# Will this change to a Trainium2 kernel pass its check?

The kernel runs 3 model parts in a row (pythia, gemma, granited) on the 8 cores of one Trainium2 chip. It is written with Tile and Bass and kept as a source tree under src/, which a build step joins into one file. The check builds it, runs it in the instruction-level simulator with the race detector on, and compares the outputs with a reference. The source before the change passes.

## The change

~~~diff
--- a/src/common/stream.py
+++ b/src/common/stream.py
@@ -17,20 +17,20 @@
         self.ring.rotate(-n)
         return lanes
     @contextmanager
-    def section(self, name, before_dma=lambda: None):
+    def section(self, name):
         done = {}
         with self.tc.tile_critical(name=name, done=done) as section:
-            yield Section(self, done, section, before_dma)
+            yield Section(self, done, section)
         self.seen.append(section)
-    def follow(self, owner, loads, holds=None):
-        return LoadList(self, owner, loads, holds)
+    def follow(self, owner, loads):
+        return LoadList(self, owner, loads)
     def load(self, queue, out, in_):
         self.seen.append(queue.dma_start(out=out, in_=in_).ins)
     def hold_section(self, section, inst, why):
         behind(self.tc, section, inst.ins, why)
 class Section:
-    def __init__(self, stream, done, critical, before_dma):
-        self.stream, self.done, self.critical, self.before_dma = stream, done, critical, before_dma
+    def __init__(self, stream, done, critical):
+        self.stream, self.done, self.critical = stream, done, critical
         self.count, self.paced, self.turn = {}, None, 0
     def issue(self, load):
         sp, last = self.stream.nc.sync, {}
@@ -44,7 +44,6 @@
             if load.pace:
                 lane = self.paced[self.turn % load.pace]
                 self.turn += 1
-            self.before_dma()
             if load.pace and lane in self.count:
                 sp.wait_ge(lane, self.count[lane])
             sp.dma_start(out=out, in_=in_).then_inc(lane, 16)
@@ -53,35 +52,30 @@
             self.done.setdefault((lane, count), []).extend(load.tiles)
         return last
 class LoadList:
-    def __init__(self, stream, owner, loads, holds):
-        self.stream, self.owner, self.loads, self.holds = stream, owner, iter(loads), holds or {}
-        self.signals = stream.tc.alloc_semaphore(f"{owner}_signals") if holds else None
-        self.tiles, self.last_dma = {}, {}
-        self.queued = self.issued = self.given = self.newest_used = 0
+    def __init__(self, stream, owner, loads):
+        self.stream, self.owner, self.loads = stream, owner, iter(loads)
+        self.tiles, self.bursts = {}, 0
+        self.signals, self.given = None, 0
+    def issue(self, name, loads, signals=0):
+        with self.stream.section(f"{self.owner}_{name}") as section:
+            if signals:
+                self.stream.nc.sync.wait_ge(self.signals, signals)
+            for load in loads:
+                section.issue(load)
+        self.tiles.update((load.key, load.tiles[0]) for load in loads)
+        return section.critical
     def until(self, key):
         loads = []
         while not loads or loads[-1].key != key:
-            load = next(self.loads)
-            loads.append(load)
-            self.queued += len(load.moves)
-            self.tiles[load.key], self.last_dma[load.key] = load.tiles[0], self.queued - 1
-        name = key if isinstance(key, str) else "_".join(map(str, key))
-        with self.stream.section(f"{self.owner}_{name}", self.hold_next) as section:
-            for load in loads:
-                section.issue(load)
-        return section.critical
-    def __getitem__(self, key):
-        self.newest_used = max(self.newest_used, self.last_dma[key])
-        return self.tiles[key]
-    def hold_next(self):
-        if self.issued in self.holds:
-            self.stream.nc.sync.wait_ge(self.signals, self.holds[self.issued])
-        self.issued += 1
+            loads.append(next(self.loads))
+        return self.issue(key if isinstance(key, str) else "_".join(map(str, key)), loads)
+    def burst(self, n):
+        self.bursts += 1
+        self.issue(f"burst{self.bursts}", [next(self.loads) for _ in range(n)], self.given)
     def signal(self, engine):
-        if not self.holds:
-            return
+        self.signals = self.signals or self.stream.tc.alloc_semaphore(f"{self.owner}_signals")
         engine.nop().then_inc(self.signals, 1)
         self.given += 1
-        for dma, signals in self.holds.items():
-            assert signals != self.given or dma > self.newest_used, (dma, signals)
+    def __getitem__(self, key):
+        return self.tiles[key]
 
--- a/src/gemma/plan.py
+++ b/src/gemma/plan.py
@@ -13,7 +13,7 @@
     "kv_all": area(161.5, 4, "p_out", "g_mid"),
     "x_rows": area(165.5, 2.25, "p_out", "g_mid"),
     "tables": area(167.75, 4, "p_out", "g_mid"),
-    "sums": area(171.75, 2.75, "p_out", "r0d"),
+    "sums": area(171.75, 2.75, "p_out", "r2b"),
     "w_gu0": area(0, 27, "g_attn", "g_mid"),
     "recv_o": area(27, 18, "g_attn", "g_mid"),
     "part_o": area(45, 9, "g_attn", "g_mid"),
@@ -25,24 +25,24 @@
     "act": area(145.5, 2, "g_attn", "g_up"),
     "a_work": area(174.5, 14, "g_attn", "g_mid"),
     "q_work": area(188.5, 8.5, "g_attn", "g_mid"),
-    "small": area(198.5, 8.25, "g_attn", "r0d"),
-    "hid0": area(152.5, 4.5, "g_mid", "r0a"),
-    "hid1": area(157, 4.5, "g_mid", "r0c"),
+    "small": area(198.5, 8.25, "g_attn", "r2b"),
+    "hid0": area(152.5, 4.5, "g_mid", "r0b"),
+    "hid1": area(157, 4.5, "g_mid", "r1d"),
     "w_gu1": area(77.5, 27, "g_up"),
     "w_gu2": area(27, 27, "g_up"),
-    "w_down0": area(0, 13.5, "g_up", "r0c"),
-    "w_down1": area(13.5, 13.5, "g_up", "r0c"),
-    "w_down2": area(104.5, 13.5, "g_up", "r0c"),
-    "recv": area(54, 18, "g_down", "r0d"),
-    "part": area(27, 9, "g_down", "r0d"),
-    "o_mine": area(169.5, 2.25, "g_down", "r0d"),
-    "work": area(144.5, 3, "g_down", "r0d"),
+    "w_down0": area(0, 13.5, "g_up", "r1d"),
+    "w_down1": area(13.5, 13.5, "g_up", "r1d"),
+    "w_down2": area(104.5, 13.5, "g_up", "r1d"),
+    "recv": area(54, 18, "g_down", "r2b"),
+    "part": area(27, 9, "g_down", "r2b"),
+    "o_mine": area(169.5, 2.25, "g_down", "r2b"),
+    "work": area(144.5, 3, "g_down", "r2b"),
     "acc": banks(0, 4, "p_out", "g_down"),
     "turned": banks(4, 2, "p_out", "g_down"),
     "short": banks(6, 2, "p_out", "g_down"),
-    "acc_beside": banks(0, 2, "r0a", "r0d"),
-    "turned_beside": banks(2, 1, "r0a", "r0d"),
-    "short_beside": banks(3, 1, "r0a", "r0d"),
+    "acc_beside": banks(0, 2, "r0a", "r2b"),
+    "turned_beside": banks(2, 1, "r0a", "r2b"),
+    "short_beside": banks(3, 1, "r0a", "r2b"),
 }
 SCRATCH = {
     "q_work": {"junk": 1, "by_cos": 1, "by_sin": 1, "rotated": 4},
--- a/src/gemma/stage_down.py
+++ b/src/gemma/stage_down.py
@@ -50,7 +50,7 @@
     L.exchange.settle()
     L.open_window("end", first.tile)
     L.y = [first] + [Output(L, L.t[f"recv{c}"]) for c in range(NCH - 1)]
-SCRIPT = "D00 D01 D02 X00 D03 D04 D05 X01 D06 D07 X02 D10 D11 D12 X10 D13 S0 D14 N0 F0"
+SCRIPT = "D00 D01 D02 X00 D03 D04 D05 X01 D06 D07 X02 D10 D11 D12 X10 S0 D13 N0 F0"
 def table(L):
     step = lambda do: lambda *numbers: do(L, *numbers)
     return {
--- a/src/granited/layer.py
+++ b/src/granited/layer.py
@@ -2,18 +2,17 @@
 from src.common.names import ALU, F32, P
 from src.common.program import Layer
 from src.granited.config import B
-from src.granited.loads import HOLDS, LAST_OF, all_loads
+from src.granited.loads import all_loads
 from src.granited.plan import WINDOWS
 from src.granited.tables import Tables
 class Granited(Layer):
     def __init__(self, program):
         super().__init__(program, "granited", WINDOWS)
-        self.beside = "_beside"
     def psum(self):
-        return self.ring("products" + self.beside, [P, 512], F32)
+        return self.ring("products", [P, 512], F32)
     def gather(self, name, src, key=None, pattern=GATHER):
-        window = self.first if name in WINDOWS["first"].buffers else self.rest
-        window.gather(self.t[name][:], src, pattern, key)
+        window = next(w for w, spec in WINDOWS.items() if name in spec.buffers)
+        getattr(self, window).gather(self.t[name][:], src, pattern, key)
         return self.t[name]
     def source(self, tag, shape, dtype, align=32):
         self.exchange.settle_key(tag)
@@ -21,14 +20,11 @@
     def weight(self, l, tag, slot):
         n = {"q": 4, "v": 8, "o": 8, "d": 2}[tag]
         return self.w[l, f"{tag}{slot // n}"][:, slot % n]
-    def load(self, stage):
-        self.w.until(LAST_OF[stage])
     def load_early(self):
-        self.w = self.stream.follow("granited", all_loads(self), HOLDS)
-        self.load("g_up")
+        self.w = self.stream.follow("granited", all_loads(self))
+        self.w.until((0, "gu2"))
     def build_early(self):
-        self.load("g_down")
-        self.open_window("first")
+        self.open_window("gathers0")
         self.tables = Tables(self)
 def x_tile(xa, j):
     return xa[:, j // 2, B * (j % 2) : B * (j % 2) + B]
--- a/src/granited/loads.py
+++ b/src/granited/loads.py
@@ -3,9 +3,7 @@
 from src.common.weights import stacked
 from src.granited.config import LAYERS
 from src.granited.plan import PAGES, pages
-PACE = {(0, "k0"): 8, (0, "o0"): 7, (2, "kv"): 6}
-HOLDS = {}
-LAST_OF = {stage: [(l, key) for l, key, _ in pages(stage)][-1] for stage in PAGES}
+PACE = {(0, "k0"): 8, (0, "gu3"): 3}
 def layer_loads(ins, l):
     rows = {
         n: ins[n][l].rearrange("(r q t) n -> q r (t n)", r=8, t=4 if n == "w_down" else 2)
@@ -17,19 +15,20 @@
     k = ins["k_past"][l].rearrange("(i b) o (h s) e -> (b h) i (o s e)", i=2, h=8)
     v = ins["v_past"][l].rearrange("(w c) o (h s) e -> (c h) w (o s e)", c=2, h=64)
     o = stacked(ins["w_o"][l])
-    loads = {"kv": ((2, 8, 128), [(0, rows["w_k"]), (1, rows["w_v"])])}
+    loads = {"kv": ((2, 8, 128), [((0,), rows["w_k"]), ((1,), rows["w_v"])])}
     def cut(name, src, tiles, n, m, width):
         for i in range(tiles):
             part = src[:, n * i : n * (i + 1)]
             slices = [slice(a, a + m) for a in range(0, n, m)]
-            loads[f"{name}{i}"] = (n, width), [(s, part[:, s]) for s in slices]
-    cut("k", k, 2, 1, 1, 2048)
+            loads[f"{name}{i}"] = (n, width), [((s,), part[:, s]) for s in slices]
+    for n in range(2):
+        loads[f"k{n}"] = (1, 2048), [((slice(0, 1), c), k[:, n : n + 1, c]) for c in (slice(0, 1024), slice(1024, 2048))]
     cut("q", rows["w_q"], 2, 4, 2 if l else 4, 512)
     cut("v", v, 2, 8, 4 if l else 8, 256)
     cut("o", o, 2, 8, 4 if l else 8, 256)
     cut("d", rows["w_down"], 4, 2, 1, 1024)
     for n in range(8):
-        loads[f"gu{n}"] = (2, 1, 1024), [(m, rows[w][:, n : n + 1]) for m, w in ((0, "w_gate"), (1, "w_up"))]
+        loads[f"gu{n}"] = (2, 1, 1024), [((m,), rows[w][:, n : n + 1]) for m, w in ((0, "w_gate"), (1, "w_up"))]
     return loads
 def all_loads(L):
     pace, loads = None, [layer_loads(L.ins, l) for l in range(LAYERS)]
@@ -38,5 +37,5 @@
             pace = PACE.get((l, key)) or pace
             shape, moves = loads[l][key]
             t = L.place(f"{key}_{l}", [P, *shape], BF16)
-            yield Load((l, key), t, [(t[:, where], src) for where, src in moves], pace)
+            yield Load((l, key), t, [(t[(slice(None), *where)], src) for where, src in moves], pace)
 
--- a/src/granited/plan.py
+++ b/src/granited/plan.py
@@ -5,31 +5,28 @@
 AREAS = {
     "gathered0": area(76, 5, "g_down", "r1a"),
     "squares0": area(101.75, 0.5, "g_down", "r1a"),
-    "gathered1": area(54, 13, "r1a", "r2d"),
-    "squares1": area(67, 0.75, "r1a", "r2d"),
+    "gathered1": area(147.5, 5, "r1a", "r2a"),
+    "squares1": area(152.5, 0.5, "r1a", "r2a"),
+    "gathered2": area(0, 8, "r2a", "r2d"),
+    "squares2": area(8, 0.25, "r2a", "r2d"),
     "table32": area(103, 0.75, "g_down", "r2d"),
     "consts": area(138, 6.5, "g_down", "r2d"),
-    "kt0": area(85.5, 8.25, "r0a", "r2b"),
-    "kt1": area(147.5, 8.25, "r0c", "r1b"),
+    "kt": area(85.5, 8.25, "r0a", "r2b"),
     "small": area(36, 9, "r0a", "r2d"),
-    "products_beside": banks(4, 4, "r0a", "r0d"),
-    "keys_beside": banks(4, 4, "r0a", "r0d"),
-    "products": banks(0, 4, "r1a", "r2d"),
-    "keys": banks(4, 4, "r1a", "r2d"),
+    "products": banks(4, 4, "r0a", "r2d"),
+    "keys": banks(4, 4, "r0a", "r2d"),
 }
 PAGES = {
     "g_up": {0: "k0 147.5 k1 72 kv 118 q0 122 q1 161.5 v0 165.5 v1 174.5 o0 178.5 o1 182.5 gu0 186.5 gu1 190.5 gu2 194.5"},
     "g_down": {0: "gu3 45 gu4 49 gu5 93.75 gu6 97.75 gu7 126 d0 130 d1 134"},
-    "r0b": {0: "d2 72 d3 118", 1: "k0 122 k1 161.5 kv 81"},
-    "r0c": {1: "q0 165.5 q1 174.5 v0 178.5 v1 182.5"},
-    "r0d": {1: "o0 186.5 o1 190.5 gu0 194.5 gu1 45 gu2 49 gu3 93.75 gu4 97.75 gu5 126"},
-    "r1a": {
-        1: "gu6 130 gu7 134 d0 72 d1 118 d2 0 d3 4",
-        2: "k0 8 k1 12 kv 16 q0 20 q1 104.5 v0 108.5 v1 112.5 o0 27 o1 31 gu0 68 gu1 198.5 gu2 202.5 gu3 157 gu4 122 "
-           "gu5 161.5 gu6 169.5",
-    },
-    "r1b": {2: "gu7 81 d0 165.5 d1 174.5"},
-    "r1c": {2: "d2 178.5 d3 182.5"},
+    "r0b": {0: "d2 147.5 d3 72", 1: "k0 118 k1 122 kv 161.5 q0 81"},
+    "r0c": {1: "q1 165.5 v0 174.5 v1 178.5 o0 182.5"},
+    "r0d": {1: "o1 186.5 gu0 190.5 gu1 194.5 gu2 45 gu3 49 gu4 93.75 gu5 97.75 gu6 126"},
+    "r1a": {1: "gu7 130 d0 134 d1 72 d2 118 d3 122", 2: "k0 153"},
+    "r1b": {2: "k1 161.5 kv 81 q0 165.5"},
+    "r1c": {2: "q1 174.5 v0 178.5 v1 182.5 o0 186.5"},
+    "r1d": {2: "o1 190.5 gu0 194.5 gu1 45 gu2 49 gu3 93.75 gu4 97.75 gu5 126 gu6 130"},
+    "r2a": {2: "gu7 12 d0 16 d1 20 d2 104.5 d3 108.5"},
 }
 LAST_USE = {"k": "a", "kv": "a", "q": "a", "v": "b", "o": "b", "gu": "c", "d": "d"}
 def pages(stage):
@@ -45,10 +42,10 @@
         yield name, (gathered, [P, CORES, 4 * B if name.startswith("hid") else 2 * B])
         if name.startswith("x"):
             yield f"{name}_ss", (squares, [CORES, 2 * B])
-FIRST = dict(buffers("mix0 xm0 hid0 xa1", "gathered0", "squares0"))
-REST = {
-    **dict(buffers("mix1 xm1 hid1 xa2 mix2 xm2 hid2", "gathered1", "squares1")),
-    "last": ("gathered1", [B, CORES, 256]),
-}
-WINDOWS = {"first": Spec(FIRST, len(FIRST), counted=True), "rest": Spec(REST, len(REST))}
+WINDOWS = {}
+for n, names in enumerate(("mix0 xm0 hid0 xa1", "mix1 xm1 hid1 xa2", "mix2 xm2 hid2")):
+    found = dict(buffers(names, f"gathered{n}", f"squares{n}"))
+    if n == 2:
+        found["last"] = ("gathered2", [B, CORES, 256])
+    WINDOWS[f"gathers{n}"] = Spec(found, len(found), counted=True)
 
--- a/src/granited/project.py
+++ b/src/granited/project.py
@@ -3,13 +3,13 @@
 from src.common.pe import accumulate, copy_halves, grouped, product, transposes
 from src.granited.config import B, D, E, EPS, KTW, KV
 from src.granited.layer import pick_rows, x_tile
-def alloc_keys(L, l):
-    L.kt = L.place(f"kt{l % 2}", [128, 16, KTW], BF16)
+def alloc_keys(L):
+    L.kt = L.place("kt", [128, 16, KTW], BF16)
 def prep_keys(L, l, group):
     nc = L.nc
     dst = L.kt[:, :, 0:KV].rearrange("p b (h s) -> p b h s", s=32)
     for half, copy in ((0, nc.scalar.copy), (1, nc.vector.tensor_copy)):
-        ps = L.ring("keys" + L.beside, [128, 4, 16, 8], BF16)
+        ps = L.ring("keys", [128, 4, 16, 8], BF16)
         first = 8 * group + 4 * half
         transposes(nc, [
             (
--- a/src/granited/stage_decoder.py
+++ b/src/granited/stage_decoder.py
@@ -9,18 +9,17 @@
 from src.granited.residual import Residual, first_x, sum_squares
 LN_EXP, TANH = "natural_log_exp_and_others", "exp_and_others"
 ORDERS = (
-    "keys0 keys1 keys2 keys3 rope first kv q score Y0 r0b load soft D15 X11 turn mix tanh D16 D17 X12 D20 input "
-    "D21 out D22 D23 S1 N1 F1 X20 r0c load D24 gate_up D25 D26 ahead D27 X21 D30 D31 next0 D32 D33 X30 S2 N2 F2 "
-    "D34 D35 D36 D37 X31 r0d load Y1 down send next1 next2 next3 S3 N3 F3",
-    "r1a E Y2 Y3 rest load kv q r1b load score soft turn mix tanh out r1c load gate_up ahead next0 r1d down send "
-    "next1 next2 next3",
-    "r2a kv q r2b score soft turn mix tanh out r2c gate_up r2d down",
+    "signal L7 keys0 keys1 keys2 keys3 rope D14 first kv q score Y0 r0b soft D15 X11 turn mix L3 tanh D16 D17 X12 input "
+    "out L3 r0c D20 D21 S1 N1 F1 gate_up L4 r0d D22 D23 X20 D24 down ahead send L8 D25 next0 next1 next2 next3",
+    "r1a open1 kv q score r1b soft D26 turn mix L3 tanh D27 X21 D30 Y1 out L3 r1c D31 D32 gate_up L4 r1d D33 X30 D34 "
+    "S2 N2 F2 down ahead send L8 D35 D36 next0 next1 next2 next3 D37 X31 Y2",
+    "r2a open2 kv q score r2b soft turn mix L5 tanh S3 N3 F3 E out L3 r2c gate_up r2d down Y3",
 )
 def begin(L, y):
     L.arena.enter("r0a")
     L.tables.take_selections()
     L.nc.scalar.preload_act_table_set(LN_EXP)
-    alloc_keys(L, 0)
+    alloc_keys(L)
     L.tables.take_x(y)
     L.residual = Residual(L)
 def load_input(L):
@@ -32,25 +31,22 @@
 def send(L, l):
     L.xa, rows = L.residual.send(f"xa{l + 1}", L.y)
     L.sum_squares = lambda: sum_squares(L, rows)
-def ahead(L, l):
-    alloc_keys(L, l + 1)
+def ahead(L):
+    alloc_keys(L)
     L.nc.scalar.preload_act_table_set(LN_EXP)
-def enter(L, stage):
-    L.arena.enter(stage)
-    if stage == "r1a":
-        L.beside = ""
 def run(L, beside):
     for l in range(LAYERS):
+        stages = {f"r{l}{part}": (lambda stage: lambda: L.arena.enter(stage))(f"r{l}{part}") for part in "abcd"}
         run_script(ORDERS[l], {
-            **{f"r{l}{part}": (lambda stage: lambda: enter(L, stage))(f"r{l}{part}") for part in "abcd"},
-            "load": lambda: L.load(L.arena.stage),
+            **stages, **beside, "L": lambda n: L.w.burst(n), "signal": lambda: L.w.signal(L.nc.vector),
+            "open": lambda n: L.open_window(f"gathers{n}"),
             "keys": lambda n: prep_keys(L, l, n), "next": lambda n: prep_keys(L, l + 1, n),
-            "rope": lambda: L.tables.rope(L.psum()), "first": lambda: first_x(L), "rest": lambda: L.open_window("rest"),
+            "rope": lambda: L.tables.rope(L.psum()), "first": lambda: first_x(L),
             "kv": lambda: project_kv(L, l), "q": lambda: project_q(L, l), "score": lambda: scores(L, l),
             "soft": lambda: softmax(L, l), "turn": lambda: turn(L, l), "mix": lambda: mix(L, l),
             "tanh": lambda: L.nc.scalar.preload_act_table_set(TANH), "input": lambda: load_input(L),
-            "out": lambda: out(L, l), "gate_up": lambda: gate_up(L, l), "ahead": lambda: ahead(L, l),
-            "down": lambda: down(L, l), "send": lambda: send(L, l), **(beside if l < 2 else {}),
+            "out": lambda: out(L, l), "gate_up": lambda: gate_up(L, l), "ahead": lambda: ahead(L),
+            "down": lambda: down(L, l), "send": lambda: send(L, l),
         }, nc=L.nc)
     see_all(L.tc, L.nc.sync, [*L.stream.seen, *L.exchange.seen])
     finish(L, L.residual.last(L.y))
@@ -63,4 +59,5 @@
         copy_in_turn(nc, t + 1)(o[:, :, t], ps[:])
     y = Output(L, L.gather("last", o[:].rearrange("b q t -> b (q t)"), "o"))
     y.store(slice(None), y.tile[:].rearrange("b r n -> b (r n)"), by_all=True, queue=nc.scalar)
+    L.exchange.settle()
 
~~~

## Review

The change rewrites the load stream, the stage plans and the script orders. The first question is which files make up src/ and where the changed stream, plan and stage files lie.

~~~text
$ wc -l src/*
     1 src/NAME
   206 src/build.py
    90 src/common/arena.py
    10 src/common/attention.py
    76 src/common/columns.py
    28 src/common/consts.py
   106 src/common/exchange.py
    20 src/common/handover.py
    17 src/common/names.py
    41 src/common/norms.py
    25 src/common/order.py
    31 src/common/pe.py
    51 src/common/program.py
    21 src/common/relay.py
    38 src/common/rows.py
    86 src/common/stream.py
    12 src/common/sums.py
    21 src/common/weights.py
    53 src/gemma/attention.py
    28 src/gemma/config.py
    31 src/gemma/layer.py
    68 src/gemma/loads.py
    93 src/gemma/oproj.py
    65 src/gemma/plan.py
    65 src/gemma/qkv.py
    44 src/gemma/stage_attention.py
    62 src/gemma/stage_down.py
    66 src/gemma/stage_up.py
    27 src/gemma/tables.py
    73 src/granited/attend.py
    22 src/granited/config.py
    39 src/granited/layer.py
    41 src/granited/loads.py
    43 src/granited/mlp.py
    53 src/granited/plan.py
    72 src/granited/project.py
    83 src/granited/residual.py
    65 src/granited/stage_decoder.py
    84 src/granited/tables.py
    15 src/main.py
    69 src/pythia/attention.py
    32 src/pythia/config.py
    46 src/pythia/loads.py
    33 src/pythia/mlp.py
    52 src/pythia/norm.py
    43 src/pythia/plan.py
    24 src/pythia/qkv.py
    32 src/pythia/stage_attention.py
    90 src/pythia/stage_norm.py
    49 src/pythia/stage_out.py
    43 src/pythia/tables.py
    49 src/schedule.py
  2634 total
~~~

The listing shows 52 files, with the stream in src/common/stream.py, 86 lines. How do Section.issue and LoadList order DMAs, lanes and waits in the unchanged source?

~~~text
$ cat -n src/common/stream.py | sed -n '1,80p'
1	from collections import deque
2	from contextlib import contextmanager
3	from src.common.order import behind
4	LANES = 16
5	PACED = 8
6	class Load:
7	    def __init__(self, key, tiles, moves, pace=0):
8	        self.key, self.moves, self.pace = key, moves, pace
9	        self.tiles = tiles if isinstance(tiles, list) else [tiles]
10	class Stream:
11	    def __init__(self, tc):
12	        self.tc, self.nc = tc, tc.nc
13	        self.ring = deque(tc.alloc_semaphore(f"lane{n}") for n in range(LANES))
14	        self.seen = []
15	    def take(self, n):
16	        lanes = [self.ring[i] for i in range(n)]
17	        self.ring.rotate(-n)
18	        return lanes
19	    @contextmanager
20	    def section(self, name, before_dma=lambda: None):
21	        done = {}
22	        with self.tc.tile_critical(name=name, done=done) as section:
23	            yield Section(self, done, section, before_dma)
24	        self.seen.append(section)
25	    def follow(self, owner, loads, holds=None):
26	        return LoadList(self, owner, loads, holds)
27	    def load(self, queue, out, in_):
28	        self.seen.append(queue.dma_start(out=out, in_=in_).ins)
29	    def hold_section(self, section, inst, why):
30	        behind(self.tc, section, inst.ins, why)
31	class Section:
32	    def __init__(self, stream, done, critical, before_dma):
33	        self.stream, self.done, self.critical, self.before_dma = stream, done, critical, before_dma
34	        self.count, self.paced, self.turn = {}, None, 0
35	    def issue(self, load):
36	        sp, last = self.stream.nc.sync, {}
37	        if load.pace:
38	            self.paced = self.paced or self.stream.take(PACED)
39	        else:
40	            (lane,) = self.stream.take(1)
41	            if lane in self.count:
42	                sp.wait_ge(lane, self.count[lane])
43	        for out, in_ in load.moves:
44	            if load.pace:
45	                lane = self.paced[self.turn % load.pace]
46	                self.turn += 1
47	            self.before_dma()
48	            if load.pace and lane in self.count:
49	                sp.wait_ge(lane, self.count[lane])
50	            sp.dma_start(out=out, in_=in_).then_inc(lane, 16)
51	            self.count[lane] = last[lane] = self.count.get(lane, 0) + 16
52	        for lane, count in last.items():
53	            self.done.setdefault((lane, count), []).extend(load.tiles)
54	        return last
55	class LoadList:
56	    def __init__(self, stream, owner, loads, holds):
57	        self.stream, self.owner, self.loads, self.holds = stream, owner, iter(loads), holds or {}
58	        self.signals = stream.tc.alloc_semaphore(f"{owner}_signals") if holds else None
59	        self.tiles, self.last_dma = {}, {}
60	        self.queued = self.issued = self.given = self.newest_used = 0
61	    def until(self, key):
62	        loads = []
63	        while not loads or loads[-1].key != key:
64	            load = next(self.loads)
65	            loads.append(load)
66	            self.queued += len(load.moves)
67	            self.tiles[load.key], self.last_dma[load.key] = load.tiles[0], self.queued - 1
68	        name = key if isinstance(key, str) else "_".join(map(str, key))
69	        with self.stream.section(f"{self.owner}_{name}", self.hold_next) as section:
70	            for load in loads:
71	                section.issue(load)
72	        return section.critical
73	    def __getitem__(self, key):
74	        self.newest_used = max(self.newest_used, self.last_dma[key])
75	        return self.tiles[key]
76	    def hold_next(self):
77	        if self.issued in self.holds:
78	            self.stream.nc.sync.wait_ge(self.signals, self.holds[self.issued])
79	        self.issued += 1
80	    def signal(self, engine):
~~~

The listing shows src/common/arena.py with 90 lines. How does the arena place areas?

~~~text
$ cat -n src/common/arena.py | sed -n '1,80p'
1	from itertools import combinations
2	from typing import NamedTuple
3	import concourse.bass as bass
4	from src.common.names import F32, P, size_of
5	KB = 1024
6	SBUF_BYTES = 831 * 256
7	BANK = 2048
8	PSUM_BYTES = 8 * BANK
9	DMA_ALIGN = 256
10	class Area(NamedTuple):
11	    start: int
12	    size: int
13	    first: str
14	    last: str
15	    banks: bool = False
16	    def meets(self, other):
17	        return self.start < other.start + other.size and other.start < self.start + self.size
18	def area(start_kb, size_kb, first, last=None):
19	    return Area(int(start_kb * KB), int(size_kb * KB), first, last or first)
20	def banks(start, count, first, last=None):
21	    return Area(start * BANK, count * BANK, first, last or first, banks=True)
22	class Arena:
23	    def __init__(self, tc, stages, plans):
24	        self.tc, self.order = tc, {stage: n for n, stage in enumerate(stages)}
25	        self.areas = {(owner, name): a for owner, plan in plans.items() for name, a in plan.items()}
26	        self.now, self.stage = 0, stages[0]
27	        self.check()
28	    def check(self):
29	        for who, a in self.areas.items():
30	            assert a.start + a.size <= (PSUM_BYTES if a.banks else SBUF_BYTES), f"area {who} ends too high"
31	        sbuf = {who: a for who, a in self.areas.items() if not a.banks}
32	        for (x, a), (y, b) in combinations(sbuf.items(), 2):
33	            together = self.order[a.first] <= self.order[b.last] and self.order[b.first] <= self.order[a.last]
34	            assert not (together and a.meets(b)), (
35	                f"areas {x} and {y} are live together and share bytes; free then: "
36	                + str(self.free(max(a.first, b.first, key=self.order.get)))
37	            )
38	    def free(self, stage):
39	        n, at, gaps = self.order[stage], 0, []
40	        live = [a for a in self.areas.values() if not a.banks and self.order[a.first] <= n <= self.order[a.last]]
41	        for a in sorted(live) + [Area(SBUF_BYTES, 0, stage, stage)]:
42	            if a.start > at:
43	                gaps.append((at / KB, (a.start - at) / KB))
44	            at = max(at, a.start + a.size)
45	        return gaps
46	    def __enter__(self):
47	        self._sb = self.tc.tile_pool(name="arena", bufs=1)
48	        self._ps = self.tc.tile_pool(name="banks", bufs=1, space=bass.MemoryType.PSUM)
49	        self.sb, self.ps = self._sb.__enter__(), self._ps.__enter__()
50	        return self
51	    def __exit__(self, *args):
52	        self._ps.__exit__(*args)
53	        self._sb.__exit__(*args)
54	    def enter(self, stage):
55	        assert self.order[stage] >= self.now, stage
56	        self.now, self.stage = self.order[stage], stage
57	    def tile(self, owner, name, shape, dtype, at, bufs):
58	        a = self.areas[owner, name]
59	        assert self.order[a.first] <= self.now <= self.order[a.last], f"{owner}'s area {name} is not live"
60	        slot = -(-size_of(shape, dtype) // BANK) * BANK if a.banks else size_of(shape, dtype)
61	        assert at + bufs * slot <= a.size, f"{owner}'s area {name} is too small"
62	        place = f"{owner}_{name}_{at}"
63	        pool = self.ps if a.banks else self.sb
64	        return pool.tile(list(shape), dtype, name=place, tag=place, bufs=bufs, offset=a.start + at)
65	class Places:
66	    def __init__(self, arena, owner):
67	        self.arena, self.owner, self.shelves = arena, owner, {}
68	    def place(self, area, shape, dtype, at=0, bufs=1):
69	        assert at % 32 == 0, (area, at)
70	        return self.arena.tile(self.owner, area, shape, dtype, at, bufs)
71	    def bank(self, area, shape=(P, 512), dtype=F32, n=0):
72	        return self.arena.tile(self.owner, area, shape, dtype, n * BANK, 1)
73	    def ring(self, area, shape, dtype=F32):
74	        return self.arena.tile(self.owner, area, shape, dtype, 0, self.arena.areas[self.owner, area].size // BANK)
75	    def shelf(self, area):
76	        if area not in self.shelves:
77	            self.shelves[area] = Shelf(self, area)
78	        return self.shelves[area]
79	class Shelf:
80	    def __init__(self, places, area):
~~~

The listing shows src/common/exchange.py with 106 lines. Which semaphores and waits does a gather window use, and what differs when counted is set?

~~~text
$ cat -n src/common/exchange.py | sed -n '1,80p'
1	from typing import NamedTuple
2	import concourse.bass as bass
3	from concourse.libnrt import PhysicalAddress, get_dma_mask_from_physical, logical_to_physical_core_id
4	from src.common.names import CORES, ENG, GROUP
5	from src.common.order import no_dep
6	GATHER = "R p f -> S p R f"
7	SCATTER = "R p S f -> S p R f"
8	RING = 56
9	IN_FLIGHT = 6
10	DMA_ENGINES = 16
11	class Spec(NamedTuple):
12	    buffers: dict
13	    arrivals: int
14	    counted: bool = False
15	    @property
16	    def slots(self):
17	        return self.arrivals + (IN_FLIGHT if self.counted else 0)
18	class Exchange:
19	    def __init__(self, tc):
20	        self.tc, self.nc = tc, tc.nc
21	        self.sent = []
22	        self.seen = []
23	        self.windows = 0
24	    def open(self, name, buffers, slots, counted=False):
25	        self.windows += 1
26	        return Window(self, name, buffers, slots, counted)
27	    def settle(self, left=0):
28	        while len(self.sent) > left:
29	            self.wait_sent(0)
30	    def settle_key(self, key):
31	        for i in reversed(range(len(self.sent))):
32	            if self.sent[i][4] == key:
33	                self.wait_sent(i)
34	    def wait_sent(self, i):
35	        window, slot, n, source, _ = self.sent.pop(i)
36	        window.cc.wait_inc(slot, n, acquire_for_writing=[source], block_collective=True)
37	        window.free_sent.append(slot)
38	class Window:
39	    def __init__(self, exchange, name, buffers, slots, counted):
40	        self.exchange, self.counted = exchange, counted
41	        every = [b[:] for b in buffers]
42	        sems = RING if exchange.windows == 1 else slots
43	        with exchange.tc.collective(replica_groups=GROUP, sems=sems, shared_outs=every, stream=name) as cc:
44	            cc.wait_entry_barrier(synchronizes=every)
45	        self.cc, self.free, self.free_sent = cc, list(cc.sems)[-slots:], []
46	    def slot(self):
47	        return self.free.pop(0)
48	    def sent_slot(self):
49	        if not self.counted:
50	            return None
51	        self.exchange.settle(IN_FLIGHT - 1)
52	        return self.free_sent.pop() if self.free_sent else self.slot()
53	    def gather(self, out, in_, pattern, key=None, **sizes):
54	        self._broadcast("repeat", out, in_, pattern, key, sizes)
55	    def scatter(self, out, in_, pattern, key=None, **sizes):
56	        self._broadcast("rearrange", out, in_, pattern, key, sizes)
57	    def _broadcast(self, form, out, in_, pattern, key, sizes):
58	        sent, recv = self.sent_slot(), self.slot()
59	        inc = self.cc.remote_dma_broadcast_einops(
60	            out, in_, remote_sem=recv, local_sem=sent, sizes=sizes or None, **{form: pattern}
61	        )
62	        self.exchange.seen.append(self.cc.wait_inc(recv, inc, acquire=[out]).ins)
63	        if self.counted:
64	            n = self.exchange.nc.gpsimd.remote_dma_broadcast_local_sem_inc
65	            self.exchange.sent.append((self, sent, n, in_, key))
66	        else:
67	            self.exchange.seen.append(self.cc.last_trigger.ins)
68	    def send(self, moves_of, engines, out, source, arrivals, key=None):
69	        sent, recv = self.sent_slot(), self.slot()
70	        ends = set()
71	        for arm in self.exchange.tc.SwitchCoreId([ENG.Pool], n=128):
72	            rank = arm.logical % CORES
73	            moves = moves_of(rank)
74	            self.cc.remote_dma_fused(transfers_to(arm, moves, recv.sem, engines), local_sem=sent)
75	            ends.add(len(moves) * engines)
76	            if arrivals(rank):
77	                self.cc.wait_inc(recv, arrivals(rank), acquire=[out])
78	        (end,) = ends
79	        self.exchange.sent.append((self, sent, end, source, key))
80	    def to_pair(self, halves, mine):
~~~

Arena.check compares SBUF areas only and raises when two that are live together share bytes, and every tile takes a fixed offset; counted windows add 6 sent slots and leave the wait of each send to settle or settle_key. The change rewrites src/granited/plan.py areas and pages. What are its unchanged lines, in particular pages, AREAS of the loads and LAST_USE?

~~~text
$ cat -n src/granited/plan.py | sed -n '1,53p'
1	from src.common.arena import area, banks
2	from src.common.exchange import Spec
3	from src.common.names import CORES, P
4	from src.granited.config import B
5	AREAS = {
6	    "gathered0": area(76, 5, "g_down", "r1a"),
7	    "squares0": area(101.75, 0.5, "g_down", "r1a"),
8	    "gathered1": area(54, 13, "r1a", "r2d"),
9	    "squares1": area(67, 0.75, "r1a", "r2d"),
10	    "table32": area(103, 0.75, "g_down", "r2d"),
11	    "consts": area(138, 6.5, "g_down", "r2d"),
12	    "kt0": area(85.5, 8.25, "r0a", "r2b"),
13	    "kt1": area(147.5, 8.25, "r0c", "r1b"),
14	    "small": area(36, 9, "r0a", "r2d"),
15	    "products_beside": banks(4, 4, "r0a", "r0d"),
16	    "keys_beside": banks(4, 4, "r0a", "r0d"),
17	    "products": banks(0, 4, "r1a", "r2d"),
18	    "keys": banks(4, 4, "r1a", "r2d"),
19	}
20	PAGES = {
21	    "g_up": {0: "k0 147.5 k1 72 kv 118 q0 122 q1 161.5 v0 165.5 v1 174.5 o0 178.5 o1 182.5 gu0 186.5 gu1 190.5 gu2 194.5"},
22	    "g_down": {0: "gu3 45 gu4 49 gu5 93.75 gu6 97.75 gu7 126 d0 130 d1 134"},
23	    "r0b": {0: "d2 72 d3 118", 1: "k0 122 k1 161.5 kv 81"},
24	    "r0c": {1: "q0 165.5 q1 174.5 v0 178.5 v1 182.5"},
25	    "r0d": {1: "o0 186.5 o1 190.5 gu0 194.5 gu1 45 gu2 49 gu3 93.75 gu4 97.75 gu5 126"},
26	    "r1a": {
27	        1: "gu6 130 gu7 134 d0 72 d1 118 d2 0 d3 4",
28	        2: "k0 8 k1 12 kv 16 q0 20 q1 104.5 v0 108.5 v1 112.5 o0 27 o1 31 gu0 68 gu1 198.5 gu2 202.5 gu3 157 gu4 122 "
29	           "gu5 161.5 gu6 169.5",
30	    },
31	    "r1b": {2: "gu7 81 d0 165.5 d1 174.5"},
32	    "r1c": {2: "d2 178.5 d3 182.5"},
33	}
34	LAST_USE = {"k": "a", "kv": "a", "q": "a", "v": "b", "o": "b", "gu": "c", "d": "d"}
35	def pages(stage):
36	    for l, words in PAGES[stage].items():
37	        words = words.split()
38	        yield from ((l, key, float(at)) for key, at in zip(words[::2], words[1::2]))
39	for stage in PAGES:
40	    for l, key, at in pages(stage):
41	        tag = key.rstrip("0123456789")
42	        AREAS[f"{key}_{l}"] = area(at, 4, stage, f"r{l - 1}d" if tag == "k" and l else f"r{l}{LAST_USE[tag]}")
43	def buffers(layer_names, gathered, squares):
44	    for name in layer_names.split():
45	        yield name, (gathered, [P, CORES, 4 * B if name.startswith("hid") else 2 * B])
46	        if name.startswith("x"):
47	            yield f"{name}_ss", (squares, [CORES, 2 * B])
48	FIRST = dict(buffers("mix0 xm0 hid0 xa1", "gathered0", "squares0"))
49	REST = {
50	    **dict(buffers("mix1 xm1 hid1 xa2 mix2 xm2 hid2", "gathered1", "squares1")),
51	    "last": ("gathered1", [B, CORES, 256]),
52	}
53	WINDOWS = {"first": Spec(FIRST, len(FIRST), counted=True), "rest": Spec(REST, len(REST))}
~~~

The gathers of xm and xa depend on the residual code. In which order, and from which sources, does src/granited/residual.py send xm and xa?

~~~text
$ cat -n src/granited/residual.py | sed -n '1,80p'
1	from src.common.arena import DMA_ALIGN
2	from src.common.names import ACTF, ALU, BF16, F32
3	from src.common.pe import accumulate, product
4	from src.granited.config import B, LAYERS
5	ONE_ROW = "R p f -> S (R p) f"
6	class Residual:
7	    ORDER = [(which, l) for l in range(LAYERS) for which in (1, 0)]
8	    def __init__(self, L):
9	        self.L = L
10	        self.sent = 0
11	    def _gain(self, table, n):
12	        which, l = self.ORDER[n]
13	        return table[:, which, l if which else l + 1, :]
14	    def _next_gx(self):
15	        L = self.L
16	        self.gx = L.small("gx", [128, 64], F32, bufs=2)
17	        L.nc.vector.tensor_tensor(
18	            self.gx[:].rearrange("q (t b) -> q t b", t=2),
19	            self.x[:].rearrange("q (t b) -> q t b", t=2),
20	            self._gain(L.tables.gains, self.sent).unsqueeze(2).to_broadcast([128, 2, B]),
21	            op=ALU.mult,
22	        )
23	    def load(self, xs):
24	        L = self.L
25	        ps = L.psum()
26	        for t in range(2):
27	            product(L.nc, ps[:, 32 * t : 32 * t + 32], xs[:, t::2], L.ident[0:B, 0:B])
28	        self.x = L.small("resid", [128, 64], F32, bufs=2)
29	        L.nc.vector.tensor_copy(self.x[:], ps[:, 0:64])
30	        self._next_gx()
31	    def send(self, name, y):
32	        L, nc = self.L, self.L.nc
33	        pay = L.source("pay", [128, 64], BF16, DMA_ALIGN)
34	        half = self._gain(L.tables.half_gains, self.sent)
35	        for t in range(2):
36	            s = slice(32 * t, 32 * t + 32)
37	            nc.vector.scalar_tensor_tensor(
38	                pay[:, s], y[:, s], half[:, t : t + 1], self.gx[:, s], op0=ALU.mult, op1=ALU.add
39	            )
40	        L.w.signal(nc.vector)
41	        got = L.gather(name, pay[:], "pay")
42	        x = L.small("resid", [128, 64], F32, bufs=2)
43	        nc.vector.scalar_tensor_tensor(x[:], y, 0.5, self.x[:], op0=ALU.mult, op1=ALU.add)
44	        self.x = x
45	        self.sent += 1
46	        sq = L.small("sq", [128, 64], BF16)
47	        nc.vector.tensor_tensor(sq[:], x[:], x[:], op=ALU.mult)
48	        ps = L.psum()
49	        accumulate(nc, ps[0:1, 0:B], [(L.consts.ones[:, 0:1], sq[:, B * t : B * t + B]) for t in range(2)])
50	        row = L.source("row", [1, 2 * B], BF16)
51	        nc.vector.tensor_copy(row[:, 0:B], ps[0:1, 0:B])
52	        nc.vector.tensor_tensor(row[:, B : 2 * B], ps[0:1, 0:B], row[:, 0:B], op=ALU.subtract)
53	        got_ss = L.gather(name + "_ss", row[:], "row", ONE_ROW)
54	        if self.sent < len(self.ORDER) - 1:
55	            self._next_gx()
56	        return got, got_ss
57	    def last(self, y):
58	        out = self.L.small("lastx", [128, 64], BF16)
59	        self.L.nc.vector.scalar_tensor_tensor(out[:], y, 0.5, self.x[:], op0=ALU.mult, op1=ALU.add)
60	        return out
61	def sum_squares(L, rows):
62	    ss = L.psum()[:, 0:B]
63	    accumulate(L.nc, ss, [(L.consts.ones[0:8, :], rows[:, B * h : B * h + B]) for h in range(2)])
64	    return ss
65	def first_x(L):
66	    nc, c = L.nc, L.tables
67	    xa = L.small("xa_0", [128, 8, 64], BF16)
68	    sq = L.small("sq_0", [128, 512], BF16)
69	    ps = L.psum()
70	    for j in range(16):
71	        product(nc, ps[:, B * j : B * j + B], c.x_all[:, j::16], L.ident[0:B, 0:B])
72	    nc.vector.tensor_tensor(
73	        xa[:].rearrange("p r (t b) -> p (r t) b", b=B),
74	        ps[:].rearrange("p (j b) -> p j b", b=B),
75	        c.gain0[:].unsqueeze(2).to_broadcast([128, 16, B]),
76	        op=ALU.mult,
77	    )
78	    nc.scalar.activation(sq[:], ps[:], ACTF.Square)
79	    L.xa, L.sum_squares = xa, lambda: first_sum_squares(L, sq)
80	def first_sum_squares(L, sq):
~~~

The change makes the beside script run into r2b, with Y3 in r2d. Which work do D, X, S, N, F, Y and E do, and on which tiles, in src/gemma/stage_down.py?

~~~text
$ cat -n src/gemma/stage_down.py | sed -n '1,62p'
1	from src.common.handover import Output
2	from src.common.names import ALU, BF16, CORES, F32, P
3	from src.common.norms import square_sum
4	from src.common.order import no_dep, run_script
5	from src.common.pe import accumulate, copy_in_turn
6	from src.gemma.config import DS, JG, MJ, NCH, TC
7	from src.gemma.oproj import power, row_mean, row_sum
8	from src.gemma.plan import PIECES
9	def project_down(L, c, b):
10	    nc = L.nc
11	    if b == 0:
12	        L.exchange.settle_key(("part", c - 2))
13	        L.part[c] = L.place("part", [P, CORES, DS], BF16, bufs=2)
14	    ps = L.acc([P, DS])
15	    accumulate(nc, ps[:], [
16	        (L.hid[c // 2][:, k, c % 2, :], L.w_down[k // JG][:, k % JG, b * DS : (b + 1) * DS]) for k in range(MJ)
17	    ])
18	    copy_in_turn(nc, b)(L.part[c][:, b, :], ps[:])
19	def exchange_piece(L, c, n):
20	    L.layout.scatter(L.end, L.t[f"recv{c}"], L.part[c], slice(*PIECES[c][n]), ("part", c))
21	def sum_rows(L, c):
22	    nc = L.nc
23	    L.ps_y2[c] = L.short([P, DS])
24	    L.layout.add_parts(L.ps_y2[c], L.t[f"recv{c}"])
25	    L.st_mine[2, c] = L.shelf("work").tile("ss2", [P, 1], F32, bufs=2)
26	    if c == 0:
27	        L.squares = L.shelf("work").tile("squares", [P, DS], BF16)
28	    inst = square_sum(nc, L.squares[:], L.ps_y2[c][:], L.st_mine[2, c][:])
29	    if c:
30	        no_dep(L.tc, inst.ins, L.last_square.ins, "nothing reads the squares")
31	    L.last_square = inst
32	    L.y2[c] = L.shelf("work").tile("y2", [P, DS], F32, bufs=2)
33	    nc.vector.tensor_tensor(L.y2[c][:], L.ps_y2[c][:], L.gains[:, 2, :], ALU.mult)
34	def row_norm(L, c):
35	    total = row_sum(L, L.st_mine[2, c])
36	    r3 = L.shelf("work").tile("r3", [P, 1], F32, bufs=2)
37	    row_mean(L, r3, total)
38	    power(L, r3)
39	    L.nc.vector.scalar_tensor_tensor(
40	        L.o_mine[:, c, :], L.y2[c][:], r3[:], L.x1[:, c, :], ALU.mult, ALU.add
41	    )
42	def finish(L, c):
43	    to = L.layout.send_to_root if c else L.layout.gather
44	    to(L.end, L.y[c].tile, L.o_mine[:, c, :])
45	def store(L, c):
46	    L.y[c].store(slice(c * TC, (c + 1) * TC), L.y[c].tile[:].rearrange("t b f -> t (b f)"))
47	def begin(L):
48	    L.o_mine = L.place("o_mine", [P, NCH, DS], BF16)
49	    first = Output.place(L, "y1", [P, CORES, DS])
50	    L.exchange.settle()
51	    L.open_window("end", first.tile)
52	    L.y = [first] + [Output(L, L.t[f"recv{c}"]) for c in range(NCH - 1)]
53	SCRIPT = "D00 D01 D02 X00 D03 D04 D05 X01 D06 D07 X02 D10 D11 D12 X10 D13 S0 D14 N0 F0"
54	def table(L):
55	    step = lambda do: lambda *numbers: do(L, *numbers)
56	    return {
57	        "D": step(project_down), "X": step(exchange_piece), "S": step(sum_rows), "N": step(row_norm),
58	        "F": step(finish), "Y": step(store), "E": L.exchange.settle,
59	    }
60	def run(L):
61	    run_script(SCRIPT, table(L), nc=L.nc)
62	    L.beside = "_beside"
~~~

The stage order decides which areas are live together. What does src/schedule.py run, and in which order?

~~~text
$ cat -n src/schedule.py | sed -n '1,49p'
1	from src.common.arena import area
2	from src.common.program import Layer
3	from src.gemma import stage_attention as gemma_attention
4	from src.gemma import stage_down as gemma_down
5	from src.gemma import stage_up as gemma_up
6	from src.gemma.layer import Gemma
7	from src.gemma.tables import spread_gain_a
8	from src.granited import stage_decoder as decoder
9	from src.granited.layer import Granited
10	from src.pythia import stage_attention as pythia_attention
11	from src.pythia import stage_norm as pythia_norm
12	from src.pythia import stage_out as pythia_out
13	from src.pythia.config import NT
14	from src.pythia.plan import WINDOWS
15	STAGES = "p_norm p_attn p_up p_out g_attn g_mid g_up g_down r0a r0b r0c r0d r1a r1b r1c r1d r2a r2b r2c r2d".split()
16	SHARED = {
17	    "consts": area(206.75, 1, "p_norm", "r2d"),
18	    "y0": area(77.5, 20, "p_out", "g_attn"),
19	    "y1": area(81, 4.5, "g_down", "r0a"),
20	}
21	def run(program):
22	    enter = program.arena.enter
23	    pythia, gemma, granited = Layer(program, "pythia", WINDOWS), Gemma(program), Granited(program)
24	    pythia_norm.run(pythia)
25	    enter("p_attn")
26	    pythia_attention.run(pythia)
27	    enter("p_up")
28	    pythia_attention.run_up(pythia)
29	    enter("p_out")
30	    pythia_out.load_residual(pythia)
31	    gemma.load_early()
32	    pythia_out.begin(pythia)
33	    gemma.build_early()
34	    for i in range(NT):
35	        pythia_out.run_tile(pythia, i)
36	        if i == 0:
37	            spread_gain_a(gemma)
38	    enter("g_attn")
39	    gemma_attention.run(gemma, pythia.y)
40	    enter("g_up")
41	    gemma_up.load(gemma)
42	    granited.load_early()
43	    gemma_up.run(gemma)
44	    enter("g_down")
45	    gemma_down.begin(gemma)
46	    granited.build_early()
47	    gemma_down.run(gemma)
48	    decoder.begin(granited, gemma.y[0])
49	    decoder.run(granited, beside=gemma_down.table(gemma))
~~~

exchange.py gives the first window 56 semaphores and later ones their own slots, and the change moves E (settle) behind open1 and open2. Which buffers and arrivals do the gemma windows have, and which areas stay unchanged in src/gemma/plan.py?

~~~text
$ cat -n src/gemma/plan.py | sed -n '1,65p'
1	from src.common.arena import area, banks
2	from src.common.exchange import Spec
3	from src.common.names import CORES, P
4	from src.gemma.config import DS, NCH, TC
5	AREAS = {
6	    "w_k": area(97.5, 4.5, "p_out", "g_attn"),
7	    "w_v": area(102, 4.5, "p_out", "g_attn"),
8	    "w_q": area(106.5, 9, "p_out", "g_attn"),
9	    "w_o": area(115.5, 9, "p_out", "g_mid"),
10	    "rotary": area(124.5, 2, "p_out", "g_mid"),
11	    "gain_row": area(152.5, 4.5, "p_out", "g_attn"),
12	    "gain_a": area(157, 4.5, "p_out", "g_attn"),
13	    "kv_all": area(161.5, 4, "p_out", "g_mid"),
14	    "x_rows": area(165.5, 2.25, "p_out", "g_mid"),
15	    "tables": area(167.75, 4, "p_out", "g_mid"),
16	    "sums": area(171.75, 2.75, "p_out", "r0d"),
17	    "w_gu0": area(0, 27, "g_attn", "g_mid"),
18	    "recv_o": area(27, 18, "g_attn", "g_mid"),
19	    "part_o": area(45, 9, "g_attn", "g_mid"),
20	    "xT": area(57.5, 13.5, "g_attn"),
21	    "qT": area(71, 2, "g_attn", "g_mid"),
22	    "kT": area(73, 2, "g_attn", "g_mid"),
23	    "kv_mine": area(75, 2, "g_attn", "g_mid"),
24	    "h2T": area(127.5, 18, "g_attn", "g_up"),
25	    "act": area(145.5, 2, "g_attn", "g_up"),
26	    "a_work": area(174.5, 14, "g_attn", "g_mid"),
27	    "q_work": area(188.5, 8.5, "g_attn", "g_mid"),
28	    "small": area(198.5, 8.25, "g_attn", "r0d"),
29	    "hid0": area(152.5, 4.5, "g_mid", "r0a"),
30	    "hid1": area(157, 4.5, "g_mid", "r0c"),
31	    "w_gu1": area(77.5, 27, "g_up"),
32	    "w_gu2": area(27, 27, "g_up"),
33	    "w_down0": area(0, 13.5, "g_up", "r0c"),
34	    "w_down1": area(13.5, 13.5, "g_up", "r0c"),
35	    "w_down2": area(104.5, 13.5, "g_up", "r0c"),
36	    "recv": area(54, 18, "g_down", "r0d"),
37	    "part": area(27, 9, "g_down", "r0d"),
38	    "o_mine": area(169.5, 2.25, "g_down", "r0d"),
39	    "work": area(144.5, 3, "g_down", "r0d"),
40	    "acc": banks(0, 4, "p_out", "g_down"),
41	    "turned": banks(4, 2, "p_out", "g_down"),
42	    "short": banks(6, 2, "p_out", "g_down"),
43	    "acc_beside": banks(0, 2, "r0a", "r0d"),
44	    "turned_beside": banks(2, 1, "r0a", "r0d"),
45	    "short_beside": banks(3, 1, "r0a", "r0d"),
46	}
47	SCRATCH = {
48	    "q_work": {"junk": 1, "by_cos": 1, "by_sin": 1, "rotated": 4},
49	    "a_work": {
50	        "s": 2, "prob": 2, "probT": 2, "mix_mine": 2, "yg": 2, "junk_y": 1, "h2": 1, "h2_left": 1, "x1t": 3,
51	        "neg_max": 3, "sums": 3, "inv": 3, "st": 4, "su": 4, "r1": 4, "r2": 4,
52	    },
53	}
54	PIECES = (((0, 3), (3, 6), (6, 8)),) * 2 + (((0, 4), (4, 8)),) * 2
55	WINDOWS = {
56	    "pair": Spec({
57	        "kv_all": ("kv_all", [P, NCH, 2, 2, TC]),
58	        "x_rows": ("x_rows", [P, NCH, DS]),
59	    }, arrivals=2 * NCH, counted=True),
60	    "rows": Spec({
61	        "recv_o": ("recv_o", [P, NCH, CORES, DS]),
62	        "h2T": ("h2T", [P, NCH, CORES, DS]),
63	    }, arrivals=3 * NCH, counted=True),
64	    "end": Spec({f"recv{c}": ("recv", [P, CORES, DS]) for c in range(NCH)}, sum(map(len, PIECES)) + NCH, counted=True),
65	}
~~~

The slots are 2*NCH plus 6 for pair and 3*NCH plus 6 for rows, with the end window counted too. How does tile.py allocate a collective's semaphores and what does it require of earlier windows and sends?

~~~text
$ grep -rnE 'def (collective|alloc_semaphore|tile_critical|wait_entry_barrier|_ring|close|_alloc)|sems_ring|_sem_ring|stream:|SEM_POOL|num_semaphores|recycl|outstanding|stream=' lib/concourse/tile.py
(library or docs, not printed)
~~~

The matches in tile.py include lines on collectives between 1856 and 2331. How are the slots of one window picked from the pool, given the live ones?

~~~text
$ cat -n lib/concourse/tile.py | sed -n '2054,2133p'
(library or docs, not printed)
~~~

In tile.py each window takes the next slots of the ring. Its ready signal waits, besides other things, for every arrival that was announced up to then on those slots, except on slots that count as settled. The change puts down ahead of next0 in layer 0 and layer 1, with products and keys both on banks 4 to 7. How long do src/granited/mlp.py's PSUM tiles live, and is the result of down read before the next keys?

~~~text
$ cat -n src/granited/mlp.py | sed -n '1,43p'
1	from src.common.arena import DMA_ALIGN
2	from src.common.names import ACTF, ALU, BF16, F32
3	from src.common.norms import half_inverse_root_dve
4	from src.common.pe import accumulate, grouped
5	from src.granited.config import B, D, EPS
6	from src.granited.layer import pick_rows, x_tile
7	def out_proj(L, l):
8	    y, mix = L.psum(), L.mix
9	    for t in range(2):
10	        accumulate(L.nc, y[:, 32 * t : 32 * t + 32], [
11	            (L.weight(l, "o", j)[:, t::2], mix[:, j // 2, 32 * (j % 2) : 32 * (j % 2) + 32]) for j in range(16)
12	        ])
13	    return y[:, 0:64]
14	def gate_up(L, l):
15	    nc = L.nc
16	    gu = L.psum()
17	    st = L.small("stm", [128, 8], F32)
18	    columns = lambda i, j: L.w[l, f"gu{i // 2}"][:, :, 0, 512 * (i % 2) + 128 * j : 512 * (i % 2) + 128 * j + 128]
19	    for i in grouped(nc, gu[:, 0:256], 16, lambda i, j: (x_tile(L.xm, i), columns(i, j))):
20	        if i == 4:
21	            pick_rows(L, L.sum_squares(), 1.0 / D, st[:, 0:1])
22	            rh, rr = half_inverse_root_dve(nc, st, EPS)
23	    th = L.small("th", [128, 128], F32)
24	    nc.scalar.activation(th[:], gu[:, 0:128], ACTF.Tanh, scale=rh)
25	    ga = L.small("ga", [128, 128], F32)
26	    nc.vector.scalar_tensor_tensor(ga[:], th[:], 1.0, gu[:, 0:128], op0=ALU.add, op1=ALU.mult)
27	    hid = L.small("hid", [128, 128], BF16)
28	    nc.vector.scalar_tensor_tensor(hid[:], ga[:], rr, gu[:, 128:256], op0=ALU.mult, op1=ALU.mult)
29	    ht = L.source("ht", [128, 128], BF16, DMA_ALIGN)
30	    nc.vector.transpose(ht[:], hid[:].rearrange("p (f t) -> p t f", t=4))
31	    L.w.signal(nc.vector)
32	    L.hid = L.gather(f"hid{l}", ht[:], "ht")
33	def down(L, l):
34	    hid, y = L.hid, L.psum()
35	    for t in range(2):
36	        accumulate(L.nc, y[:, B * t : B * t + B], [
37	            (
38	                L.weight(l, "d", j // 4)[:, 256 * (j % 4) + t : 256 * (j % 4) + 256 : 2],
39	                hid[:, j // 4, B * (j % 4) : B * (j % 4) + B],
40	            )
41	            for j in range(32)
42	        ])
43	    L.y = y[:, 0:64]
~~~

mlp.py and residual.py show send reading the down product, and the new ORDERS put send before next0 to next3. The semaphore total stays uncounted, and the scheduler's placing of the signals is likely harmless.

## Verdict

1. The change stretches Gemma's down stage into r2b, loads Granited's weights after gu2 of layer 0 in bursts behind vector signals, opens three counted windows and keeps one kt.
2. Bytes: each new page follows its tenant's last use. kv_2 at 81 follows q0_1 (r1a), k0_2 ends at 157 where hid1 begins, gathered1 follows d2_0 (r0d), and gathered2 at 0 to 8 follows w_down0, whose last D37 stands in r1d. Arena.check guards areas.
3. Send sources: E once settled before rest opened. Now part (27 to 36), o_mine and small receive no load or window afterwards, so open1 and open2 overwrite no source. Counted gathers settle by key in L.source, and finish settles the rest.
4. Ring of 56: pair 14, rows 18, end 20, gathers0 12, gathers1 12, gathers2 11. From rows on, the slots are 14 to 31, 32 to 51, 52 to 7, 8 to 19 and 20 to 30, so gathers2 misses end, and rows was settled.
5. Banks: Gemma keeps 0 to 3, Granited 4 to 7. residual.send reads the down product before next0.
6. Bursts: the SP wait counts only nops traced earlier, which have no operands, so a hang is unlikely. The scheduler's placing was not seen and stays the heaviest risk. Lanes are listed in done.
7. Open: the total of semaphores with one more window and granited_signals; likely within the limit.

Forecast: passes.

## The check

~~~text
tile_stack_pythia_gemma_granited.py: 50 modules, 2462 lines
Relative error of output 0 in the simulator: 3.907e-03
Relative error of output 1 in the simulator: 6.517e-03
Relative error of output 2 in the simulator: 7.697e-03
1 passed
~~~

## What the pass rests on

The check passed, so the answer of the run is that the changed kernel builds, runs and matches the reference with errors up to 7.697e-03. The bursts put several DMAs on each of three lanes. Does the pass rest on Section.issue's wait before a lane is used again?

In Section.issue of src/common/stream.py, sp.wait_ge(lane, self.count[lane]) holds each paced DMA until the earlier one of its section on its lane, if any, has landed. With PACE 3, a burst of seven loads puts 14 DMAs on three lanes, and each adds 16. Without the wait, two DMAs of one section are in flight on one semaphore, and where done lists for a tile a count that a later DMA on that lane goes past, that count can be made up by pieces of the later DMA. The reader's wait then no longer identifies its own load, and the detector should report a semaphore race.

~~~diff
--- a/src/common/stream.py
+++ b/src/common/stream.py
@@ -44,8 +44,6 @@
             if load.pace:
                 lane = self.paced[self.turn % load.pace]
                 self.turn += 1
-            if load.pace and lane in self.count:
-                sp.wait_ge(lane, self.count[lane])
             sp.dma_start(out=out, in_=in_).then_inc(lane, 16)
             self.count[lane] = last[lane] = self.count.get(lane, 0) + 16
         for lane, count in last.items():
~~~

The kernel should build, and the simulator should stop with a SemaphoreRace on a lane semaphore, because a wait for one load's count can be met by increments of two DMAs in flight on that lane.

~~~text
tile_stack_pythia_gemma_granited.py: 50 modules, 2460 lines
E   concourse.bass_interp.WorkerRaceCondition: Worker process crashed during simulation: 1 (exit code 1), 2 (exit code 1), 3 (exit code 1), 4 (exit code 1), 5 (exit code 1), 6 (exit code 1), 7 (exit code 1), 8 (exit code 1)
E   Worker 1 raised bass_rust.SemaphoreRace: PE (I-18458) waits for semaphore $110 lane9 >= 160, which can be met by SP (I-5868) (incremented it to 160) and also by SP (I-5884) (incremented it to 192): on hardware the wait may pass after either.
E   (The other workers' errors are in this exception's `raised`, and on stderr.)
1 failed
~~~

## Why

The changed kernel passed. In src/common/stream.py, Section.issue makes the sync queue wait for a paced lane's count before it issues another DMA of the section on that lane; the change left this wait in place. With it removed, worker 1 raised a SemaphoreRace: PE's wait for lane9 >= 160 could be met by SP's increment to 160 and also by its increment to 192. The removal applied to all paced sections, and the message does not say whether lane9 carried a burst at PACE 3. The new areas, the counted windows, the later settle and the signals were not isolated. To carry away: with each paced DMA held until its lane's earlier count in the section the kernel passed, and without that hold a reader's wait could be met by another DMA's increment.

Read before the verdict: src/common/stream.py:1-80, src/common/arena.py:1-80, src/common/exchange.py:1-80, src/granited/plan.py:1-53, src/granited/residual.py:1-80, src/gemma/stage_down.py:1-62, src/schedule.py:1-49, src/gemma/plan.py:1-65, lib/concourse/tile.py:2054-2133, src/granited/mlp.py:1-43.
